# Will this change to a Trainium2 kernel pass its check?

The kernel runs 3 model parts in a row (qformer, siglip, santa) on the 8 cores of one Trainium2 chip. It is written with Tile and Bass and kept as a source tree under src/, which a build step joins into one file. The check builds it, runs it in the instruction-level simulator with the race detector on, and compares the outputs with a reference. The source before the change passes.

## The change

~~~diff
--- a/src/santa/layer.py
+++ b/src/santa/layer.py
@@ -13,14 +13,16 @@
         s.pool.did(k.nc.gpsimd.memset(t[:], 1.0))
     select(p.pick[:], [[0, 12]], -80, 1)
     select(p.mask[:], [[1, 12], [0, 16]], 0, -1)
-def weights(k, p):
+def query_weights(k, p):
     with Section(k, "t_weights") as s:
         for view in (p.q_got[:, 0:8, :], p.q_got[:, 16:24, :], p.kT[:, 12 * 321 :], p.mix_all[:, 8:11, :]):
             s.pool.settle()
             s.pool.did(k.nc.gpsimd.memset(view, 0.0))
         projections.query_weights(k, s, p, 3)
+        warm(k, 6)
+def new_weights(k, p):
+    with Section(k, "t_new_weights") as s:
         projections.new_weights(k, s, p, 4)
-        warm(k, 6)
 def turn_keys(k, p):
     with Section(k, "t_keys") as s:
         keys.turn(k, s, p, (0, 1, 2, 4))
--- a/src/schedule.py
+++ b/src/schedule.py
@@ -72,19 +72,17 @@
         qformer.self_half(k, p)
         st.after("o_0")
         qformer_load.cross(k, p, st)
-        santa_load.new_weights(k, t, st)
         extra = [*siglip_load.vectors(k, k.stack4), *santa_load.vectors(k, t, k.stack4)]
         more_vectors(k, "vectors4", k.nc.sync, k.stack4, extra)
         qformer.first_out(k, p)
         qformer.cross_queries(k, p)
         st.after("v")
         qformer_load.late(k, p, st)
-        qformer_load.up_weights(k, p, st)
         siglip_load.out_rest(k, st)
         qformer.cross_half(k, p)
         st.after("mix1")
+        qformer_load.up_weights(k, p, st)
         qformer_load.down_weights(k, p, st)
-        santa_load.half(k, st, "w_q", t.w_q, 0)
         qformer.second_out(k, p)
         st.after("x1_0")
         siglip_load.loads(k, s, st, ("w_q", "w_v", "w_k"))
@@ -92,7 +90,8 @@
         pack(k, s)
         st.after("y_1")
         siglip_load.out_weights(k, s, st, slice(0, 4))
-        santa_load.half(k, st, "w_q", t.w_q, 1)
+        for i in range(2):
+            santa_load.half(k, st, "w_q", t.w_q, i)
         between(k, p, s)
         st.after("s_x0_0")
         siglip_load.out_weights(k, s, st, slice(4, 8))
@@ -101,17 +100,19 @@
         siglip.attention(k, s)
         natural(k, "y0_rows", p.y0T, p.y0, 6, (6,))
         send(k, "y0", k.y0_all, p.y0)
-        santa.weights(k, t)
+        santa.query_weights(k, t)
         st.after("s_mix")
         siglip_load.down_weights(k, s, st)
         siglip.out(k, s)
         st.after("s_x1e_0")
         santa_load.cache(k, "k_past", t.k_nat, st)
+        santa_load.new_weights(k, t, st)
         siglip.late_send(k, s)
         siglip.early_ffn(k, s)
         st.after("s_ye_0")
         santa_load.half(k, st, "w_o", t.w_o, 0)
         siglip.late_up(k, s)
+        santa.new_weights(k, t)
         last(k, s, t)
         st.after("t_h_0")
         santa_load.cache(k, "v_past", t.v_nat, st)
~~~

## Review

The diff moves santa_load.new_weights, qformer_load.up_weights and santa_load.half for w_q inside src/schedule.py, and splits santa.weights into two sections. Which order of loads, st.after marks and compute sections does the unchanged schedule have around these hunks?

~~~text
$ cat -n src/schedule.py | sed -n '45,124p'
45	        self.col, self.wide, self.cols, self.col16 = columns.col, columns.wide, columns.cols, columns.col16
46	        self.stream, self.warm = Stream(self), Warm(put, BF)
47	        self.y0_all = self.nc.dram_tensor("y0_all", [256, 768], BF)
48	        self.y1_all = self.nc.dram_tensor("y1_all", [256, 1152], BF)
49	        self.w_rest = self.nc.dram_tensor("w_rest", [128, 1152], BF)
50	def between(k, p, s):
51	    with Section(k, "q_end") as sec:
52	        a = qformer.close(k, sec, p)
53	        siglip_residual.enter(k, sec, s, p.y0T, a)
54	    s.x0.send(k)
55	def last(k, s, t):
56	    with Section(k, "s_end") as sec:
57	        santa_residual.enter(k, sec, t, s.y1T, siglip.close(k, sec, s, EARLY, 0))
58	    t.h.send(k)
59	def run(tc, ins, outs):
60	    k = State(tc, ins, outs)
61	    m, st = k.memory, k.stream
62	    p, s, t = QformerPlan(m), SiglipPlan(m), SantaPlan(m)
63	    with tc.manual_schedule():
64	        halves = [*p.x, p.o, p.y, *s.halves(), t.h]
65	        names = ["k", "v", "mix1", "y0", "s_mix", "y1", "t_res", "t_q", "t_mix", "t_y", *[n for h in halves for n in h.names()]]
66	        shared = [*p.shared(), *s.shared(), *t.shared(), k.y0_all, k.y1_all]
67	        k.x = Exchanges(k, names, shared, GATED, m.kept.put)
68	        setup(k, p, lambda k, s: santa.tables(k, s, t))
69	        qformer_load.first(k, p, st)
70	        qformer_load.later_vectors(k, k.stack3)
71	        more_vectors(k, "vectors3", k.nc.sync, k.stack3)
72	        qformer.self_half(k, p)
73	        st.after("o_0")
74	        qformer_load.cross(k, p, st)
75	        santa_load.new_weights(k, t, st)
76	        extra = [*siglip_load.vectors(k, k.stack4), *santa_load.vectors(k, t, k.stack4)]
77	        more_vectors(k, "vectors4", k.nc.sync, k.stack4, extra)
78	        qformer.first_out(k, p)
79	        qformer.cross_queries(k, p)
80	        st.after("v")
81	        qformer_load.late(k, p, st)
82	        qformer_load.up_weights(k, p, st)
83	        siglip_load.out_rest(k, st)
84	        qformer.cross_half(k, p)
85	        st.after("mix1")
86	        qformer_load.down_weights(k, p, st)
87	        santa_load.half(k, st, "w_q", t.w_q, 0)
88	        qformer.second_out(k, p)
89	        st.after("x1_0")
90	        siglip_load.loads(k, s, st, ("w_q", "w_v", "w_k"))
91	        qformer.ffn(k, p)
92	        pack(k, s)
93	        st.after("y_1")
94	        siglip_load.out_weights(k, s, st, slice(0, 4))
95	        santa_load.half(k, st, "w_q", t.w_q, 1)
96	        between(k, p, s)
97	        st.after("s_x0_0")
98	        siglip_load.out_weights(k, s, st, slice(4, 8))
99	        siglip_load.up_weights(k, s, st)
100	        gains(k, s)
101	        siglip.attention(k, s)
102	        natural(k, "y0_rows", p.y0T, p.y0, 6, (6,))
103	        send(k, "y0", k.y0_all, p.y0)
104	        santa.weights(k, t)
105	        st.after("s_mix")
106	        siglip_load.down_weights(k, s, st)
107	        siglip.out(k, s)
108	        st.after("s_x1e_0")
109	        santa_load.cache(k, "k_past", t.k_nat, st)
110	        siglip.late_send(k, s)
111	        siglip.early_ffn(k, s)
112	        st.after("s_ye_0")
113	        santa_load.half(k, st, "w_o", t.w_o, 0)
114	        siglip.late_up(k, s)
115	        last(k, s, t)
116	        st.after("t_h_0")
117	        santa_load.cache(k, "v_past", t.v_nat, st)
118	        siglip.late_down(k, s, "s_down_l", (0, 1))
119	        santa.queries_half(k, t)
120	        st.after("t_q")
121	        santa_load.half(k, st, "w_o", t.w_o, 1)
122	        for _ in k.x.on_first(SP):
123	            store(k, k.outs[0], k.y0_all)
124	        santa.turn_keys(k, t)
~~~

The unchanged schedule loads new_weights after o_0 (line 75), and runs santa.weights at line 104 ahead of st.after("s_mix"); the change puts the load behind s_x1e_0. The import of Stream is not shown, but line 46 builds it from common code. How does src/common/stream.py implement after, and which semaphore or engine does a load wait on?

~~~text
$ cat -n src/common/stream.py | sed -n '1,60p'
1	SLOTS = 12
2	RUN = 768
3	def chunks(n, run=RUN):
4	    parts = -(-n // run)
5	    cuts = [n * i // parts for i in range(parts + 1)]
6	    return [slice(a, b) for a, b in zip(cuts, cuts[1:])]
7	class Stream:
8	    def __init__(self, k):
9	        self.k, self.turn, self.gate = k, 0, None
10	        self.ring = [k.tc.alloc_semaphore(f"ring{i}") for i in range(SLOTS)]
11	    def take(self):
12	        self.turn += 1
13	        return self.ring[(self.turn - 1) % SLOTS]
14	    def load(self, tensor, *parts, reads=(), run=RUN, queue=None):
15	        sem, queue = self.take(), queue or self.k.nc.sync
16	        gate, self.gate = self.gate, None
17	        tensors = [t[:] for t in (tensor, gate, *reads) if t is not None]
18	        pieces = [(v[..., c], x[..., c]) for v, x in parts for c in chunks(v.shape[-1], run)]
19	        with self.k.tc.tile_critical(name=f"load{self.turn}", done={(sem, 16 * len(pieces)): tensors}):
20	            if gate is not None:
21	                queue.keepalive_nop([queue.lower_ap(gate[:])])
22	            for view, source in pieces:
23	                queue.dma_start(out=view, in_=source).then_inc(sem, 16)
24	    def after(self, event):
25	        self.gate = self.k.x.gates[event] if isinstance(event, str) else event
~~~

Stream.after only stores a gate, and the next load consumes it with a keepalive_nop on its queue (stream.py lines 16, 20-21, 25); twelve ring semaphores are taken in turn (lines 10-13). Which load calls exist in src/, and in which functions do new_weights, half, up_weights and down_weights from the diff issue theirs?

~~~text
$ grep -rnE '\.load\(|def (new_weights|up_weights|down_weights|half|cross|late|first|loads|out_weights|out_rest|cache|vectors)\(|\.take\(\)' src
src/common/stream.py:15:        sem, queue = self.take(), queue or self.k.nc.sync
src/common/setup.py:37:    parts, sem = [*stack.parts, *[x for _, *xs in extra for x in xs]], k.stream.take()
src/qformer/load.py:32:def first(k, p, st):
src/qformer/load.py:34:    st.load(p.w_o, (p.w_o[:, 0, :], k.ins["qformer_w_o"][own_columns(k.pid), :]))
src/qformer/load.py:37:        st.load(t, (t[:], src[:, :, cols]))
src/qformer/load.py:38:    st.load(p.w_ck, (p.w_ck[:], blocks(k, "w_ck")))
src/qformer/load.py:39:    st.load(p.x_own, (p.x_own[0:12, :], x[bass.ds(k.pid * 12, 12), :]), (p.x_own[12:32, :], x[bass.ds(k.pid * 20 + 96, 20), :]))
src/qformer/load.py:40:def cross(k, p, st):
src/qformer/load.py:41:    st.load(p.w_cv, (p.w_cv[:], blocks(k, "w_cv")))
src/qformer/load.py:42:    st.load(p.w_cq, (p.w_cq[:], blocks(k, "w_cq")[:, :, own_columns(k.pid)]))
src/qformer/load.py:43:def out_weights(k, name, t, st):
src/qformer/load.py:45:    st.load(t, *[(t[:, e::2, :], src[64 * e : 64 * e + 128, :, :]) for e in range(2)])
src/qformer/load.py:46:def late(k, p, st):
src/qformer/load.py:48:def up_weights(k, p, st):
src/qformer/load.py:49:    st.load(p.w_up, (p.w_up[:], blocks(k, "w_up")))
src/qformer/load.py:50:def down_weights(k, p, st):
src/qformer/load.py:51:    st.load(p.w_down, (p.w_down[:], blocks(k, "w_down")))
src/santa/projections.py:12:def new_weights(k, s, p, bank):
src/santa/load.py:3:def cache(k, name, t, st):
src/santa/load.py:5:    st.load(t, (t[:].rearrange("p b i e -> p b (i e)"), src))
src/santa/load.py:6:def new_weights(k, p, st):
src/santa/load.py:7:    st.load(p.kv_raw, *[(p.kv_raw[:, :, 16 * n : 16 * n + 16], blocks(k, name)) for n, name in enumerate(("w_k", "w_v"))])
src/santa/load.py:8:def half(k, st, name, pair, i, queue=None):
src/santa/load.py:9:    st.load(pair[i], (pair[i][:], blocks(k, name)[:, 8 * i : 8 * i + 8, :]), queue=queue)
src/santa/load.py:10:def vectors(k, p, stack):
src/siglip/load.py:5:def loads(k, p, st, which):
src/siglip/load.py:8:            st.load(t, (t[:], blocks(k, name)))
src/siglip/load.py:9:def up_weights(k, p, st):
src/siglip/load.py:11:    st.load(p.w_up, (p.w_up[:, :, 0:FF], w[:, :, bass.ds(k.pid * FF, FF)]), (p.w_up[:, :, FF:], w[:, :, bass.ds(k.pid * REST + 8 * FF, REST)]))
src/siglip/load.py:12:def down_weights(k, p, st):
src/siglip/load.py:15:    st.load(p.w_down, main, (p.w_down[0:REST, 4, :], src[bass.ds(k.pid * REST + 8 * FF, REST), :]))
src/siglip/load.py:16:def out_rest(k, st):
src/siglip/load.py:18:    st.load(k.w_rest, (k.w_rest.rearrange("(r e) c -> e r c", r=8), src[128:144, :, :]))
src/siglip/load.py:19:def out_weights(k, p, st, cores):
src/siglip/load.py:23:    st.load(t, (t[:, 0:4, :], w[0:128, cores, :]), *rest, reads=[k.w_rest] if rest else ())
src/siglip/load.py:24:def vectors(k, stack):
~~~

The diff names the sections of santa.weights, which it splits; t_weights also holds memset views and warm. Where do w_q, w_o, w_up, w_down and the other Plan tiles get their memory in src/, that is, which put calls with which offsets stand in the plans?

~~~text
$ grep -rnE '\.put\(|put\(' src
src/common/norm.py:8:        self.cen, self.out, self.sq = put("n_cen", [128, 288], F32), put("n_out", [128, 288], F32), put("n_sq", [128, 288], BF)
src/common/norm.py:9:        self.near, self.rstd = put("n_near", [128, 288], BF), put("n_rstd", [128, 32], F32)
src/common/halves.py:7:        self.give = give or [put(f"{name}_give{i}", [128, hi - lo, width], BF) for i, (lo, hi) in enumerate(spans(cuts))]
src/common/halves.py:8:        self.all = [put(f"{name}_all{i}", [128, 8, (hi - lo) * width], BF) for i, (lo, hi) in enumerate(spans(cuts))]
src/common/halves.py:25:        self.give, self.got = ([put(f"{name}_{n}{i}", [128, 8, width * (hi - lo)], BF) for i, (lo, hi) in enumerate(spans(cuts))] for n in ("give", "got"))
src/common/warm.py:4:        self.source = put("warm", [128, 512], dtype)
src/common/arena.py:34:    def put(self, name, shape, dtype):
src/common/consts.py:7:        self.ones, self.ident = put("ones", [128, 128], BF), put("ident", [128, 128], BF)
src/common/consts.py:8:        self.epses = put("epses", [128, 2], F32)
src/common/vectors.py:5:        self.raw = put(name + "_raw", [rows, 128], dtype)
src/common/vectors.py:6:        self.cols, self.cols16 = put(name + "_cols", [128, rows], F32), put(name + "_cols16", [128, rows], BF)
src/common/exchange.py:13:        self.gates = {n: put(f"gate_{n}", [1, 2], F32) for n in gated}
src/common/attend.py:100:        self.diag, self.pT = put("a_diag", [128, 4, 128], BF), put("a_pT", [128, 24, 128], BF)
src/common/attend.py:101:        self.maxes, self.recip = put("a_maxes", [128, 8], F32), put("a_recip", [128, 512], F32)
src/common/carry.py:7:        self.cols = put(name, [128, n], F32)
~~~

The load list shows santa/load.py line 7 writing p.kv_raw for new_weights and line 9 writing pair[i] for half; puts in the plans did not match, so those plans use another form, and arena.py line 34 defines put. In src/santa, where is kv_raw placed, together with w_q and k_nat, and at which offsets?

~~~text
$ cat -n src/santa/plan.py | sed -n '1,60p'
1	from src.common.arena import BF, F32
2	from src.common.carry import Carried
3	from src.common.halves import Gathered
4	CUTS = (0, 9)
5	class Plan:
6	    def __init__(self, m):
7	        p = m.early.again().put
8	        self.kv_raw = p("t_kv_raw", [128, 16, 32], BF)
9	        self.kv_f32, self.w_kv = p("t_kv_f32", [128, 16, 32], F32), p("t_w_kv", [128, 9, 32], BF)
10	        self.w_q, self.w_o = ([p(f"t_{n}{i}", [128, 8, 256], BF) for i in range(2)] for n in ("w_q", "w_o"))
11	        p = m.kept.put
12	        self.row = p("t_row", [1, 256], BF)
13	        self.pick, self.mask = p("t_pick", [128, 12], BF), p("t_mask", [12, 192], BF)
14	        p = m.outs.again().put
15	        self.k_nat, self.v_nat = p("t_k_nat", [80, 12, 4, 128], BF), p("t_v_nat", [80, 12, 4, 128], BF)
16	        p = m.last.put
17	        self.kT = p("t_kT", [128, 12 * 321 + 48], BF)
18	        self.res_give, self.res_got = p("t_res_give", [128, 16 * 12], BF), p("t_res_got", [128, 8, 24], BF)
19	        self.h = Gathered(p, "t_h", CUTS, 12)
20	        self.b_q, self.b_kv = Carried(p, "c_t_q", 2), Carried(p, "c_t_kv", 1)
21	        self.q_give, self.q_got = p("t_q_give", [128, 8, 24], BF), p("t_q_got", [128, 24, 24], BF)
22	        self.kv_give, self.k_new, self.v_new = p("t_kv_give", [32, 8, 12], BF), p("t_k_new", [128, 12], BF), p("t_v_new", [128, 12], BF)
23	        self.v_rows, self.p_new = p("t_v_rows", [12, 128], BF), p("t_p_new", [12, 192], BF)
24	        self.pT = p("t_pT", [81, 4, 192], BF)
25	        self.rows = p("t_rows", [128, 2, 322], BF)
26	        self.mix_give, self.mix_all = p("t_mix_give", [128, 192], BF), p("t_mix_all", [128, 11, 192], BF)
27	        self.y, self.y_all = p("t_y", [96, 256], BF), p("t_y_all", [96, 8, 256], BF)
28	    def shared(self):
29	        return [self.res_got, *self.h.all, self.q_got, self.k_new, self.v_new, self.mix_all, self.y_all]
~~~

The definition grep pointed to src/santa/projections.py line 12 for new_weights, which the diff now calls from a later section t_new_weights with bank 4, while query_weights keeps bank 3. Which tiles do both functions read and write, and which PSUM banks do they use?

~~~text
$ cat -n src/santa/projections.py | sed -n '1,60p'
1	from concourse import mybir
2	from src.common.matmul import chain
3	from src.siglip.pack import add, scale
4	ALU = mybir.AluOpType
5	ACT = mybir.ActivationFunctionType
6	def w_q(p, j):
7	    return p.w_q[j // 8][:, j % 8, :]
8	def query_weights(k, s, p, bank):
9	    p.b_q.make(k, s, lambda j, i: w_q(p, j)[:, 128 * i : 128 * i + 128], 16, "t_b_a", [(0, 2, 128, "t_b_q", 0)], bank)
10	    s.act.wait((s.pe, s.pe.n))
11	    add(k, s, "t_g_a", lambda j: w_q(p, j), 9, 7, scale(k, s, "t_g_a", lambda j: w_q(p, j), 9, 7, 6))
12	def new_weights(k, s, p, bank):
13	    nc = k.nc
14	    p.b_kv.make(k, s, lambda j, i: p.kv_raw[:, j, :], 16, "t_b_a", [(0, 1, 32, "t_b_kv", 0)], bank)
15	    s.dve.did(nc.vector.tensor_tensor(p.kv_f32[:], p.kv_raw[:], k.wide("t_g_a", 32), ALU.mult))
16	    s.dve.settle()
17	    s.dve.did(nc.vector.tensor_tensor(p.w_kv[:, 0:7, :], p.kv_f32[:, 0:7, :], p.kv_f32[:, 9:16, :], ALU.add))
18	    s.dve.did(nc.vector.tensor_copy(p.w_kv[:, 7:9, :], p.kv_f32[:, 7:9, :]))
19	def queries(k, s, p):
20	    nc = k.nc
21	    ps = [k.arena.bank(bank)[0:rows, 0:96] for bank, rows in ((4, 128), (5, 128), (2, 32))]
22	    views = [t.rearrange("p (c b) -> p c b", b=12) for t in ps]
23	    marks = [s.pe.did(chain(nc, ps[h], [(w_q(p, j)[:, 128 * h : 128 * h + 128], p.h.block(j)) for j in range(9)])) for h in range(2)]
24	    marks.append(s.pe.did(chain(nc, ps[2], [(p.w_kv[:, j, :], p.h.block(j)) for j in range(9)])))
25	    s.dve.wait(marks[0])
26	    a = s.dve.did(nc.vector.tensor_scalar(p.q_give[:, :, 0:12], views[0], p.b_q.col(0), None, ALU.add))
27	    s.act.wait(marks[1])
28	    b = s.act.did(nc.scalar.activation(p.q_give[:, :, 12:24], views[1], ACT.Identity, bias=p.b_q.col(1)))
29	    s.dve.wait(marks[2])
30	    c = s.dve.did(nc.vector.tensor_scalar(p.kv_give[:], views[2], p.b_kv.col(0, 0, 32), None, ALU.add))
31	    s.hand(p.q_give, a, b)
32	    s.hand(p.kv_give, c)
~~~

The santa plan puts kv_raw, kv_f32, w_kv, w_q and w_o into m.early.again() (lines 7-10), and both projections use carried columns. Line 34 of arena.py defines put. How does again share bytes?

~~~text
$ cat -n src/common/arena.py | sed -n '1,75p'
1	from concourse import mybir
2	BF = mybir.dt.bfloat16
3	F32 = mybir.dt.float32
4	SIZE = {BF: 2, F32: 4}
5	SLAB = 206 * 1024
6	class Arena:
7	    def __init__(self, nc):
8	        self.nc = nc
9	        self.base = (nc.sbuf_base + 31) // 32 * 32
10	        self.slab = nc.alloc_sbuf_tensor("slab", [128, SLAB], mybir.dt.uint8)
11	        self.top = 0
12	        self.psum = [nc.alloc_psum_tensor(f"bank{i}", [128, 512], F32) for i in range(8)]
13	        self.tensors = {t.name: t for t in self.psum}
14	    def at(self, name, shape, dtype, offset):
15	        n = SIZE[dtype]
16	        for s in shape[1:]:
17	            n *= s
18	        end = offset + (n + 31) // 32 * 32
19	        assert end <= SLAB, f"{name} ends at {end}, past the slab"
20	        t = self.nc.alloc_sbuf_tensor_at(name, list(shape), dtype, offset=self.base + offset)
21	        self.tensors[t.name] = t
22	        return t, end
23	    def region(self, name, size):
24	        r = Region(self, name, self.top, size)
25	        self.top += size
26	        assert self.top <= SLAB, f"{name} ends at {self.top}"
27	        return r
28	    def bank(self, i, dtype=F32):
29	        ap = self.psum[i][:]
30	        return ap if dtype == F32 else ap.bitcast(dtype)
31	class Region:
32	    def __init__(self, arena, name, start, size):
33	        self.arena, self.name, self.start, self.size, self.top = arena, name, start, size, start
34	    def put(self, name, shape, dtype):
35	        t, self.top = self.arena.at(name, shape, dtype, self.top)
36	        assert self.top <= self.start + self.size, f"{name} ends at {self.top - self.start} of {self.size} in {self.name}"
37	        return t
38	    def again(self, offset=0):
39	        return Region(self.arena, self.name, self.start + offset, self.size - offset)
~~~

Region.again() at lines 38-39 restarts a region at a given offset, by default its first byte, and tracks no occupant, so two plans can share bytes by offset alone. Which tiles of the qformer and siglip plans lie in the regions early, outs and last, and how are the regions sized?

~~~text
$ grep -rnE 'm\.[a-z_]+\.(put|again)|region\(| p\("|\bp\(name|= p\(|put\("[a-z]|p\(f"' src
src/schedule.py:28:        self.kept = a.region("kept", 25 * 1024)
src/schedule.py:29:        self.early = a.region("early", 44544)
src/schedule.py:30:        self.outs = a.region("outs", 24576)
src/schedule.py:31:        self.siglip = a.region("siglip", 29120)
src/schedule.py:32:        self.siglip_out = a.region("siglip_out", 20736)
src/schedule.py:33:        self.work = a.region("work", 62 * 1024)
src/schedule.py:40:        put = m.kept.put
src/schedule.py:67:        k.x = Exchanges(k, names, shared, GATED, m.kept.put)
src/common/norm.py:8:        self.cen, self.out, self.sq = put("n_cen", [128, 288], F32), put("n_out", [128, 288], F32), put("n_sq", [128, 288], BF)
src/common/norm.py:9:        self.near, self.rstd = put("n_near", [128, 288], BF), put("n_rstd", [128, 32], F32)
src/common/warm.py:4:        self.source = put("warm", [128, 512], dtype)
src/common/arena.py:23:    def region(self, name, size):
src/common/consts.py:7:        self.ones, self.ident = put("ones", [128, 128], BF), put("ident", [128, 128], BF)
src/common/consts.py:8:        self.epses = put("epses", [128, 2], F32)
src/common/attend.py:100:        self.diag, self.pT = put("a_diag", [128, 4, 128], BF), put("a_pT", [128, 24, 128], BF)
src/common/attend.py:101:        self.maxes, self.recip = put("a_maxes", [128, 8], F32), put("a_recip", [128, 512], F32)
src/qformer/plan.py:12:        p = m.early.put
src/qformer/plan.py:14:        self.x_nat = [p("x_nat0", [96, 768], BF), p("x_nat1", [80, 768], BF), p("x_nat2", [80, 768], BF)]
src/qformer/plan.py:15:        self.x_own = p("x_own", [32, 768], BF)
src/qformer/plan.py:16:        self.mem_nat = [p("mem_nat0", [128, 4, 768], BF), p("mem_nat1", [128, 4, 640], BF)]
src/qformer/plan.py:18:        self.memT = p("memT", [128, 11, 512], BF)
src/qformer/plan.py:19:        p = m.outs.put
src/qformer/plan.py:20:        self.w_o, self.w_co = p("w_o", [128, 1, 768], BF), p("w_co", [128, 8, 768], BF)
src/qformer/plan.py:21:        p = m.kept.put
src/qformer/plan.py:22:        self.y0T = p("y0T", [128, 6, 32], BF)
src/qformer/plan.py:23:        self.y0 = p("y0", [32, 768], BF)
src/qformer/plan.py:24:        p = m.work.put
src/qformer/plan.py:25:        self.w_up = p("w_up", [128, 6, 384], BF)
src/qformer/plan.py:26:        self.w_down = p("w_down", [128, 3, 768], BF)
src/qformer/plan.py:27:        self.xT = p("xT", [128, 6, 256], BF)
src/qformer/plan.py:28:        self.row_v = p("q_row_v", [1, 128], BF)
src/qformer/plan.py:29:        self.masked_bias = p("masked_bias", [128, 2], F32)
src/qformer/plan.py:31:        self.qz = p("qz", [128, 3, 128], BF)
src/qformer/plan.py:32:        self.kT = p("kT", [128, 2, 512], BF)
src/qformer/plan.py:33:        self.v = p("v", [128, 2, 4 * 128], BF)
src/qformer/plan.py:34:        self.kT_self = p("kT_self", [128, 256], BF)
src/qformer/plan.py:35:        self.v_self = p("v_self", [128, 2, 128], BF)
src/qformer/plan.py:36:        self.k_give, self.v_give = ([p(f"{n}_give{h}", [128, 512], BF) for h in range(2)] for n in "kv")
src/qformer/plan.py:37:        self.mix_give = p("mix_give", [128, 8, 32], BF)
src/qformer/plan.py:38:        self.mix_got = p("mix_got", [128, 8, 32], BF)
(81 lines in all)
~~~

The qformer plan puts w_up first in m.work (lines 24-25); the listing shows 40 of 81 lines, so the siglip tenants and last were not shown. Projections pass bank 4 to b_kv.make in the new section. Which code uses the PSUM banks, and where do Section, late_up and the remaining again() regions stand?

~~~text
$ grep -rnE 'arena\.bank|bank\(|class Section|again\(|Region\(|def (late_up|early_ffn|close|late_send|late_down|make|enter)\(' src
src/schedule.py:34:        self.last = self.work.again(36 * 1024)
src/common/turn.py:5:    ps = k.arena.bank(bank, BF)[:, 0 : n * rows].rearrange("p (j r) -> p j r", r=rows)
src/common/turn.py:12:    ps = k.arena.bank(bank, BF)[0:cols, 0 : 128 * n]
src/common/norm.py:11:    def make(view):
src/common/norm.py:23:    mean, var = (k.arena.bank(b)[:, 0:width] for b in (bank, bank + 1))
src/common/halves.py:32:        ps = k.arena.bank(bank)[:, 0 : w * self.cuts[-1]]
src/common/warm.py:7:        k.nc.tensor.matmul(k.arena.bank(BANK)[:, 0:cols], lhsT=k.consts.ones[:], rhs=k.warm.source[:, 0:cols], start=True, stop=True)
src/common/arena.py:24:        r = Region(self, name, self.top, size)
src/common/arena.py:28:    def bank(self, i, dtype=F32):
src/common/arena.py:38:    def again(self, offset=0):
src/common/arena.py:39:        return Region(self.arena, self.name, self.start + offset, self.size - offset)
src/common/lines.py:20:class Section:
src/common/vectors.py:23:        ps = k.arena.bank(bank, BF)[:, 0 : self.rows]
src/common/ffn.py:7:    ps = [k.arena.bank(banks[m])[0:n, 0 : 8 * x.width] for m, n in enumerate(blocks)]
src/common/ffn.py:29:        ps = k.arena.bank(banks[turn])[:, 0 : cols * n]
src/common/out_proj.py:5:    ps = k.arena.bank(bank)[:, 0 : nb * width].rearrange("p (j t) -> p j t", t=width)
src/common/exchange.py:73:    def close(self):
src/common/attend.py:28:            ps = k.arena.bank(rings.rows[i % len(rings.rows)])[0:m, 0 : 128 * each]
src/common/attend.py:46:            ps = k.arena.bank(rings.shifted[i % len(rings.shifted)])[:, 0 : m * each]
src/common/attend.py:61:        total = k.arena.bank(rings.sums[u % len(rings.sums)])[:, 0:m]
src/common/attend.py:74:        o = k.arena.bank(rings.outputs[u % len(rings.outputs)])
src/common/carry.py:8:    def make(self, k, s, w, nb, norm_bias, parts, bank):
src/common/carry.py:9:        ps = k.arena.bank(bank)
src/qformer/self_attention.py:12:    kps, qps = a.bank(3)[:, 0:256], a.bank(4)[:, 0:256]
src/qformer/self_attention.py:13:    vps = a.bank(6)[:, 0:256].rearrange("p (t c) -> p t c", c=128)
src/qformer/layer.py:74:def close(k, s, p):
src/qformer/memory.py:28:        ins = k.nc.tensor.matmul(k.arena.bank(KEYS[h]), lhsT=p.w_ck[:, j, 64 * h : 64 * h + 128], rhs=p.memT[:, j, :], start=j == 0, stop=j == 10)
src/qformer/memory.py:31:    ps, bias, give = k.arena.bank(KEYS[h]), k.col(f"q_b_ck{h}"), p.k_give[h]
src/qformer/memory.py:44:        ps = k.arena.bank(bank)[:, 0:384].rearrange("p (t c) -> p t c", c=192)
src/qformer/cross_attention.py:12:    ps = k.arena.bank(3)[:, 0:256]
src/qformer/residual.py:6:def close(k, s, p, ps, ready, names, fill=(), end=False):
src/santa/layer.py:45:        ps = k.arena.bank(0)[:, 0:256]
src/santa/projections.py:21:    ps = [k.arena.bank(bank)[0:rows, 0:96] for bank, rows in ((4, 128), (5, 128), (2, 32))]
src/santa/plan.py:7:        p = m.early.again().put
src/santa/plan.py:14:        p = m.outs.again().put
src/santa/attention.py:11:    nc, kT, (lo, hi), ps = k.nc, p.kT[:], UNITS[u], k.arena.bank(u)
src/santa/attention.py:32:        ps, top, bias = k.arena.bank(u)[0:rows, 0:321], maxes[0:rows, u : u + 1], maxes[0:rows, u + 2 : u + 3]
src/santa/attention.py:43:        ps = k.arena.bank(3 + u, BF)[0:81, 0 : 4 * rows].rearrange("p (i c) -> p i c", i=4)
src/santa/attention.py:50:    total, new, o = k.arena.bank(5)[:, 0:192], k.arena.bank(2)[0:12, 0:192], k.arena.bank(6)[:, 0:192]
src/santa/residual.py:7:def enter(k, s, p, y1T, first):
(51 lines in all)
~~~

The list put no siglip line among its first 40: schedule.py line 34 shows last as work.again(36 KiB), and lines.py line 20 holds Section. Open are kv_raw and kv_f32 at early bytes 0 to 3072, now live between s_x1e_0 and s_end, and bank 4 there. Which regions and banks does siglip use around early_ffn and late_up?

~~~text
$ grep -rnE 'm\.(early|outs|siglip|siglip_out|work|last|kept)|again\(|[Bb]ank|BANK|Section\(|def (early_ffn|late_up|late_send|late_down|close|out)\(|ffn\.' src/siglip
src/siglip/layer.py:12:    with Section(k, "s_attention") as s:
src/siglip/layer.py:17:def out(k, p):
src/siglip/layer.py:18:    with Section(k, "s_out") as s:
src/siglip/layer.py:25:def early_ffn(k, p):
src/siglip/layer.py:26:    with Section(k, "s_ffn_e") as s:
src/siglip/layer.py:30:def late_send(k, p):
src/siglip/layer.py:32:def late_up(k, p):
src/siglip/layer.py:33:    with Section(k, "s_up_l") as s:
src/siglip/layer.py:36:def late_down(k, p, name, turns):
src/siglip/layer.py:37:    with Section(k, name) as s:
src/siglip/layer.py:39:def close(k, s, p, group, bank):
src/siglip/layer.py:40:    ps, a = p.y[group].fold(k, s, bank)
src/siglip/layer.py:45:    with Section(k, "s_end_l") as s:
src/siglip/pack.py:7:    with Section(k, "s_pack") as s:
src/siglip/pack.py:26:    with Section(k, "s_gains") as s:
src/siglip/plan.py:10:        p = m.siglip.put
src/siglip/plan.py:14:        p = m.early.again(24576).put
src/siglip/plan.py:16:        p = m.siglip_out.put
src/siglip/plan.py:18:        p = m.kept.put
src/siglip/plan.py:21:        p = m.work.again().put
src/siglip/attention.py:11:    ps, marks = [k.arena.bank(bank)[0:108, 0:256] for bank in (4, 5, 6, 3)], []
src/siglip/attention.py:23:    ps = k.arena.bank(4, BF)[:, 0:352].rearrange("p (t i c) -> p t i c", t=2, c=44)
~~~

The siglip tiles in early start at byte 24576 (siglip/plan.py line 14); santa's seven tiles there end at 1024+2048+576+4*4096=20032, so those byte ranges do not meet. Bank 4 between s_up_l and s_end is open. Which PSUM banks do early_ffn, late_up and close in siglip/layer.py use?

~~~text
$ cat -n src/siglip/layer.py | sed -n '1,60p'
1	from concourse import mybir
2	from src.common.ffn import down, up
3	from src.common.lines import Section
4	from src.common.out_proj import project
5	from src.common.warm import warm
6	from src.siglip import attention as heads
7	from src.siglip import residual
8	from src.siglip.config import EARLY, FF_BLOCKS, LATE, SPAN
9	ALU = mybir.AluOpType
10	GELU, EXP = "gelu_apprx_tanh_and_others", "natural_log_exp_and_others"
11	def attention(k, p):
12	    with Section(k, "s_attention") as s:
13	        s.act.touch(p.qk[:, 1:2, :], p.v, k.attn.pT)
14	        s.dve.touch(p.qk[:, 0:1, :], k.attn.diag, k.attn.maxes, p.mix_give, p.ext_give)
15	        heads.run(k, s, p)
16	    k.x.scatter_columns("s_mix", p.mix_got[:, 0:8, :], p.mix_give[:], [(p.mix_got[:, 8, :], p.ext_give[:])])
17	def out(k, p):
18	    with Section(k, "s_out") as s:
19	        ps, a = project(k, s, lambda c: p.w_o[c // 4][:, c % 4, :] if c < 8 else p.w_o[1][:, 4, :], lambda c: p.mix_got[:, c, :], 9, 9, 0)
20	        residual.middle(k, s, p, ps, a)
21	        k.nc.scalar.preload_act_table_set(GELU)
22	    p.x1[EARLY].send(k)
23	def bias(p):
24	    return lambda m: p.b_up.col(m, 0, FF_BLOCKS[m])
25	def early_ffn(k, p):
26	    with Section(k, "s_ffn_e") as s:
27	        marks = up(k, s, p.w_up, p.x1[EARLY], FF_BLOCKS, bias(p), p.hid[EARLY], range(5))
28	        down(k, s, p.w_down, p.hid[EARLY], marks, p.y[EARLY], 0, FF_BLOCKS, (5, 6, 0))
29	    p.y[EARLY].send(k, 0)
30	def late_send(k, p):
31	    p.x1[LATE].send(k)
32	def late_up(k, p):
33	    with Section(k, "s_up_l") as s:
34	        up(k, s, p.w_up, p.x1[LATE], FF_BLOCKS, bias(p), p.hid[LATE], range(1, 6))
35	        k.nc.scalar.preload_act_table_set(EXP)
36	def late_down(k, p, name, turns):
37	    with Section(k, name) as s:
38	        down(k, s, p.w_down, p.hid[LATE], [], p.y[LATE], 0, FF_BLOCKS, (3, 4, 6), turns)
39	def close(k, s, p, group, bank):
40	    ps, a = p.y[group].fold(k, s, bank)
41	    s.dve.wait(a)
42	    lo, hi = SPAN[group]
43	    return s.dve.did(k.nc.vector.tensor_tensor(p.y1T[:, :, lo:hi], ps, p.xb[:, :, lo:hi], ALU.add))
44	def late_close(k, p):
45	    with Section(k, "s_end_l") as s:
46	        close(k, s, p, LATE, 2)
47	        warm(k, 6)
~~~

The listing pointed to the class Section at src/common/lines.py line 20, and the diff makes a second such section, t_new_weights, out of t_weights. How does a section start and end its engine lines, and does its end make the next section wait for PSUM and SBUF accesses of the section before it?

~~~text
$ cat -n src/common/lines.py | sed -n '1,70p'
1	import re
2	class Line:
3	    def __init__(self, engine, sem):
4	        self.engine, self.sem, self.n = engine, sem, 0
5	    def did(self, ins):
6	        ins.then_inc(self.sem, 1)
7	        self.n += 1
8	        return self, self.n
9	    def wait(self, *marks):
10	        for line, n in marks:
11	            self.engine.wait_ge(line.sem, n)
12	    def touch(self, *places):
13	        for place in places:
14	            first = [slice(0, 1)] * (len(place.shape) - 1) + [slice(0, 2)]
15	            self.did(self.engine.memzero(place[tuple(first)]))
16	        self.settle()
17	    def settle(self):
18	        if self.n:
19	            self.engine.wait_ge(self.sem, self.n)
20	class Section:
21	    def __init__(self, k, name):
22	        self.k, self.name, self.done, self.handed = k, name, {}, set()
23	        nc = k.nc
24	        engines = {"pe": nc.tensor, "act": nc.scalar, "dve": nc.vector, "pool": nc.gpsimd}
25	        self.pe, self.act, self.dve, self.pool = (Line(e, k.sems[n]) for n, e in engines.items())
26	        self.lines = self.pe, self.act, self.dve, self.pool
27	    def hand(self, tensor, *marks):
28	        tensor = self.k.arena.psum[tensor] if isinstance(tensor, int) else tensor
29	        for line, n in marks:
30	            self.done.setdefault((line.sem, n), []).append(tensor[:])
31	        self.handed.add(tensor.name)
32	    def counted(self, sem, total, *tensors):
33	        self.done[(sem, total)] = [t[:] for t in tensors]
34	        self.handed.update(t.name for t in tensors)
35	    def __enter__(self):
36	        self.guard = self.k.tc.tile_critical(name=self.name, done=self.done)
37	        self.guard.__enter__()
38	        return self
39	    def __exit__(self, kind, value, trace):
40	        if kind is None:
41	            tensors = self.k.arena.tensors
42	            for line in self.lines:
43	                if not line.n:
44	                    continue
45	                body = " ".join(str(i) for i in self.k.nc.cur_bb.bb.instructions if str(i.engine) == str(line.engine.engine))
46	                named = dict.fromkeys(re.findall(r"sym_ap\(([^)]*)\)", body))
47	                rest = [tensors[n][:] for n in named if n in tensors and n not in self.handed]
48	                self.done.setdefault((line.sem, line.n), []).extend(rest)
49	        return self.guard.__exit__(kind, value, trace)
~~~

lines.py lines 35-48 answer: a section is a tile_critical whose end adds to done the arena tensors named on each engine line that counted something, banks included, except those already handed or counted (lines 27-34). siglip/layer.py line 34 gives late_up banks range(1, 6), bank 4 among them, and close folds in the bank it is given. Unread and open: carry.py's make, ffn.up and Tile's own rules. Does the changed kernel pass the check?

## Verdict

1. The change delays the loads of kv_raw, w_up and half 0 of w_q, and moves santa.new_weights into a section between s_up_l and s_end. 2. Memory: santa's early tiles end at 1024+2048+576+4*4096=20032 (santa/plan.py 8-10); siglip's begin at 24576 (siglip/plan.py 14). The later life of kv_raw and kv_f32 therefore meets no siglip tile. The qformer tiles at those bytes were already overwritten behind o_0; the load now stands behind s_x1e_0, later. 3. Gates: stream.py 16-25 gives a gate to the next load; mix1 now goes to w_up, y_1 still to out_weights, s_x1e_0 still to k_past, with kv_raw behind it on sync. 4. Ring: with w_cv as load 1, w_up is 6 and kv_raw 18, a distance of 12, so they share a semaphore. w_up is likely awaited in qformer.second_out, ahead of s_x1e_0. w_rest (5) meets k_past (17), and w_down (7) meets w_o half 0 (19); their waits likely precede those gates too. This risk weighs most and likely comes out ordered. 5. Bank 4: late_up uses it (layer.py 34), and Section records the bank for Tile (lines.py 27-31 if handed, else 41-48), which likely makes t_new_weights wait. 6. Blocking: s_x1e_0 precedes kv_raw's reader in program order, and w_kv's reader, queries, likely follows in queries_half. 7. Open: carry.py and ffn.up were not read; weighed as low.

Forecast: passes.

## The check

~~~text
tile_stack_qformer_siglip_santa.py: 44 modules, 1662 lines
Relative error of output 0 in the simulator: 3.554e-03
Relative error of output 1 in the simulator: 4.883e-03
Relative error of output 2 in the simulator: 5.671e-03
1 passed
~~~

## What the pass rests on

The check passed with output errors of 3.554e-03, 4.883e-03 and 5.671e-03, which leaves open why. Stream.load, stream.py lines 17-19, names the loaded tensor in the done argument of tile_critical, and the late kv_raw load likely leans on that for its reader. Where in lib/concourse/tile.py is done handled?

~~~text
$ grep -rnE 'def tile_critical|done: |done=|\bdone\b' lib/concourse/tile.py
(library or docs, not printed)
~~~

The grep in tile.py gave lines 633, 650 and 2281, none of which handles the done argument of tile_critical. Which file under lib/concourse declares tile_critical?

~~~text
$ grep -rnE tile_critical lib/concourse
(library or docs, not printed)
~~~

The grep pointed to lib/concourse/tile_rust.pyi line 849 as the declaration of tile_critical. What does Tile make of a tensor that the body touches and done leaves out?

~~~text
$ cat -n lib/concourse/tile_rust.pyi | sed -n '849,928p'
(library or docs, not printed)
~~~

The stub at lines 849-855 gives only the type of done, not what Tile makes of an omitted tensor. The place of the kv_raw load ahead of its reader in src/schedule.py is therefore the choice to test, as an order that needs no reading of done. Does the kernel fail when the load follows santa.new_weights?

The change puts santa_load.new_weights ahead of santa.new_weights in src/schedule.py, so Tile meets the DMA into kv_raw before its readers in section t_new_weights and can make them wait for the load's done entry. With the load behind the section, b_kv.make and the multiply at projections.py lines 14-15 have no earlier writer of kv_raw to wait for. They should read the bytes of an earlier tenant: early.put (qformer/plan.py line 12) and early.again (santa/plan.py line 7) start at the same byte, so the read should be reported as a bad read.

~~~diff
--- a/src/schedule.py
+++ b/src/schedule.py
@@ -106,13 +106,13 @@
         siglip.out(k, s)
         st.after("s_x1e_0")
         santa_load.cache(k, "k_past", t.k_nat, st)
-        santa_load.new_weights(k, t, st)
         siglip.late_send(k, s)
         siglip.early_ffn(k, s)
         st.after("s_ye_0")
         santa_load.half(k, st, "w_o", t.w_o, 0)
         siglip.late_up(k, s)
         santa.new_weights(k, t)
+        santa_load.new_weights(k, t, st)
         last(k, s, t)
         st.after("t_h_0")
         santa_load.cache(k, "v_past", t.v_nat, st)
~~~

The build should pass, and the simulator should then stop in t_new_weights with a bad read of t_kv_raw, likely reported as potentially conflicting with an earlier qformer tile at the same bytes.

~~~text
tile_stack_qformer_siglip_santa.py: 44 modules, 1662 lines
E   concourse.bass_interp.WorkerFailure: Worker process crashed during simulation: 1 (exit code 1), 2 (exit code 1), 3 (exit code 1), 4 (exit code 1), 5 (exit code 1), 6 (exit code 1), 7 (exit code 1), 8 (exit code 1)
E   Worker 1 raised RuntimeError: Attempt to read data for sbuf tensor timed_kernel/t_kv_raw_198 (id: 111) accessed memory that's potentially conflicting with
E     - timed_kernel/w_q_119 (debug: Some(OpDebugInfo(OpDebugInfoData { op_name: None, tensorizer_id: None, filename: Some("tile_stack_qformer_siglip_santa.py"), lineno: Some(23), bass_funcname: Some("common_arena__Arena.at"), kernel_name: Some("test_tile_stack_qformer_siglip_santa:timed_kernel"), 
E    [len(self.mem_ids) = 153]
E   caused by RuntimeError: in instruction I-3165: OpDebugInfo(OpDebugInfoData { op_name: None, tensorizer_id: None, filename: Some("tile_stack_qformer_siglip_santa.py"), lineno: Some(47), bass_funcname: Some("common_matmul__chain"), kernel_name: Some("test_tile_stack_qformer_siglip_santa:timed_kernel"), 
E   (The other workers' errors are in this exception's `raised`, and on stderr.)
1 failed
~~~

## Why

In src/schedule.py the changed kernel issues the kv_raw load, behind k_past on the sync queue, before santa.new_weights reads the tile, and it passed. With the load moved behind that section, a matmul chain on worker 1 read t_kv_raw over bytes potentially conflicting with the tile w_q, and all eight workers crashed: no load ahead of the section had filled kv_raw. The same patch also put the load behind w_o half 0 and its gate s_ye_0 and changed its ring turn; the runs do not isolate these, nor the done entry, PSUM bank 4 or the moves of the w_up and w_q loads. In these checks the kernel passed with the kv_raw load written ahead of its reading section, before and after the change, and failed with it written behind.

Read before the verdict: src/schedule.py:45-124, src/common/stream.py:1-60, src/santa/plan.py:1-60, src/santa/projections.py:1-60, src/common/arena.py:1-75, src/siglip/layer.py:1-60, src/common/lines.py:1-70.
